# Will this change to a Trainium2 kernel pass its check?

The kernel runs 3 model parts in a row (aimv2, helium, llama1b) on the 8 cores of one Trainium2 chip. It is written with Tile and Bass and kept as a source tree under src/, which a build step joins into one file. The check builds it, runs it in the instruction-level simulator with the race detector on, and compares the outputs with a reference. The source before the change passes.

## The change

~~~diff
--- a/src/common/arena.py
+++ b/src/common/arena.py
@@ -18,7 +18,7 @@
 assert RECEIVE_END <= SLAB
 AIMV2 = SimpleNamespace(
     rows=(0, 1, 2, 3), q=4, k=5, v=6, table=7,
-    scores=(0, 1, 2, 3), weights=(4, 7), mix=(5, 6), project=(7, 1, 2, 3),
+    scores=(0, 1, 2, 3), weights=(4, 7), mix=(5, 6), project=(3, 1, 2, 3),
     gate=(4, 4, 6, 4), up=(5, 5, 7, 5), hidden=(0, 1), third=(4, 4, 6, 4), down=((6, 7), (2, 3), (2, 3), (2, 3)),
     fold=(2, 6, 2, 2), out=(2, 3, 3, 3),
 )
--- a/src/common/gains.py
+++ b/src/common/gains.py
@@ -1,21 +1,19 @@
 from src.common import arena
-from src.common.arena import wide
 from src.common.types import BF16, P
 RAW = {
     "entry": ("aimv2_g_a", 2, 4),
     "first": ("aimv2_g_m", 8, 1),
     "second": ("helium_g_a", 2, 8),
-    "third": ("llama1b_g_a", 8, 2),
+    "third": ("llama1b_g_a", 1, 16),
 }
 GROUPS = (("entry", "first"), ("second", "third"))
 class Gains:
     def __init__(self, arena_, at, end):
         self.raw = {}
-        self.raw["entry"], early = self.place(arena_, "entry", arena.HIDDEN1, arena.HIDDEN1_END)
-        self.raw["second"], _ = self.place(arena_, "second", early, arena.HIDDEN1_END)
-        for name in ("first", "third"):
-            self.raw[name], at = self.place(arena_, name, at, end)
-        self.end = at
+        self.raw["entry"], self.end = self.place(arena_, "entry", at, end)
+        at = arena.HIDDEN1
+        for name in ("first", "second", "third"):
+            self.raw[name], at = self.place(arena_, name, at, arena.HIDDEN1_END)
     def place(self, arena_, name, at, end):
         _, rows, step = RAW[name]
         return arena_.place(f"gain_{name}", [rows, step * P], BF16, at, end)
@@ -26,17 +24,18 @@
 def turn(k, number, which):
     nc, bank, columns, ident = k.nc, k.bank[number], getattr(k.consts, f"gains{which}"), k.consts.ident
     k.take(k.pe, number)
-    at = 0
+    at, total = 0, columns.shape[1]
     for name in GROUPS[which - 1]:
         _, rows, step = RAW[name]
         raw = k.gains.raw[name]
         steps = raw[:].rearrange("a (p b) -> a b p", b=step)
         for b in range(step):
-            inst = nc.tensor.transpose(wide(bank)[:, at : at + rows], steps[:, b, :], ident[0:rows, 0:rows])
+            one = dict(start=at == 0, stop=at + rows == total)
+            inst = nc.tensor.matmul(bank[:, at : at + rows], steps[:, b, :], ident[0:rows, 0:rows], **one)
             at += rows
     mark = k.pe.add(inst)
     k.pe.over(*(k.gains.raw[name] for name in GROUPS[which - 1]))
     k.dve.wait(mark)
-    k.give(k.dve.add(nc.vector.tensor_copy(columns[:], wide(bank)[:, 0:at])), number, f"gains{which}")
+    k.give(k.dve.add(nc.vector.tensor_copy(columns[:], bank[:, 0:total])), number, f"gains{which}")
     k.dve.over(bank)
 
--- a/src/common/stream.py
+++ b/src/common/stream.py
@@ -4,7 +4,7 @@
         self.tc, self.nc = tc, tc.nc
         self.ring = [tc.alloc_semaphore(f"load{i}") for i in range(RING)]
         self.next = 0
-    def load(self, name, loads, queue="sync", after=()):
+    def load(self, name, loads, queue="sync", after=(), cap=None):
         done, count, engine = {}, {}, getattr(self.nc, queue)
         with self.tc.tile_critical(name=name, done=done):
             if after:
@@ -14,7 +14,7 @@
                 i = self.next % RING
                 self.next += 1
                 count[i] = count.get(i, 0) + 16
-                engine.dma_start(dst, src).then_inc(self.ring[i], 16)
+                engine.dma_start(dst, src, **({"max_dma_last_dim": cap} if cap else {})).then_inc(self.ring[i], 16)
                 done.setdefault((self.ring[i], count[i]), []).append(tensor[:])
 def pieces(tensor, dst, src, step):
     n = dst.shape[1]
--- a/src/helium/loads.py
+++ b/src/helium/loads.py
@@ -12,8 +12,9 @@
     loads = [(raw, raw[:], k.ins[name][:, :].rearrange("(t p) c -> p t c", p=P)) for raw, name in ((b.cosn, "helium_cos"), (b.sinn, "helium_sin"))]
     k.stream.load("load_angles", loads)
 def load_front(k, b, after):
-    low, high = rows(k, b, 0), rows(k, b, 1)
-    k.stream.load("load_helium", [*low, *high], after=after)
+    k.stream.load("load_helium", [*rows(k, b, 0), rows(k, b, 1)[0]], after=after)
+def load_upper(k, b, after):
+    k.stream.load("load_helium_up", rows(k, b, 1)[1:], after=after)
 def load_back(k, b, after):
     src = k.ins["helium_w_o"][:, :].rearrange("(k p) c -> p k c", p=P)
     k.stream.load("load_helium_o", pieces(b.wo, b.wo[:], src, 8), after=after)
--- a/src/helium/project.py
+++ b/src/helium/project.py
@@ -9,7 +9,6 @@
     by_tile = out.rearrange("p (i j) -> p j i", j=KT)
     for j in range(KT):
         inst = k.nc.tensor.matmul(by_tile[:, j, :], a.zR[t][:, j, :], b.own[:, rows], start=j == 0, stop=False)
-    k.pe.over(a.zR[t], b.own)
     return inst
 def parts(b, t, h, cols):
     mix = (b.mixa, b.mixb)[h][t]
@@ -19,7 +18,7 @@
     for j, number in enumerate(HALVES):
         inst = residual(k, a, b, t, k.bank[number][:, 0:P], slice(j * P // KT, (j + 1) * P // KT))
     k.pe.add(inst)
-    k.pe.over(*(k.bank[number] for number in HALVES))
+    k.pe.over(a.zR[t], b.own, *(k.bank[number] for number in HALVES))
 def run_second(k, b, t):
     for j, number in enumerate(HALVES):
         inst = matmul.accumulate(k.nc, k.bank[number][:, 0:P], parts(b, t, 0, slice(j * P, (j + 1) * P)), start=False, stop=False)
@@ -45,7 +44,7 @@
     for h in range(HEADS):
         inst = matmul.accumulate(nc, out, parts(b, t, h, slice(0, OUT)), start=False, stop=h == HEADS - 1)
     n = k.pe.add(inst)
-    k.pe.over(b.mixa[t], b.mixb[t], b.wo)
+    k.pe.over(b.mixa[t], b.mixb[t], b.wo, a.zR[t], b.own)
     k.act.wait(n)
     b.at["projected", t] = k.give(k.act.add(nc.scalar.copy(b.ys[t][:], out)), number)
     k.act.over(k.bank[number], b.ys[t])
--- a/src/helium/qkv.py
+++ b/src/helium/qkv.py
@@ -10,8 +10,8 @@
     received, z = z_tile(a, t)
     if part < 2:
         k.take(k.pe, RAW[t][part])
+    k.pe.wait(*(b.at.get(("added", min(part, 1), j)) for j in range(KT)))
     if part == 0:
-        k.pe.wait(*(b.at.get(("added", j)) for j in range(KT)))
         for h in range(HEADS):
             cols = slice(h * P, (h + 1) * P)
             inst = matmul.accumulate(nc, k.bank[first][:, cols], [(column(b.wqkv, j, h * P, P), z[:, j, :]) for j in range(KT)])
--- a/src/helium/weights.py
+++ b/src/helium/weights.py
@@ -1,31 +1,32 @@
 from src.common.types import ACT, ALU, P
-from src.helium.config import GAIN, HEADS, PAIR, TILES
+from src.helium.config import GAIN, HEADS, KT, PAIR, TILES
 Q = HEADS * P
 def column(w, j, c, n):
     m, u = divmod(j, PAIR)
     first, width = (0, Q) if c < Q else (c - c % P, P)
     at = PAIR * first + u * width + c - first
     return w[:, m, at : at + n]
-def scale(k, b, lane, half, tiles):
+def scale(k, b, lane, half, part, tiles):
     tensor = (b.wqkv, b.wtwin)[half]
     k.take(lane, "gains2")
     for i in tiles:
         m, u = divmod(i, PAIR)
         gain = GAIN + 2 * i + half
         g = k.consts.gains2[:, gain : gain + 1]
-        for w in (column(tensor, i, 0, Q), tensor[:, m, PAIR * Q :].rearrange("p (s u c) -> p s u c", s=2, u=PAIR)[:, :, u, :]):
-            if lane is k.act:
-                n = lane.add(k.nc.scalar.activation(w, w, ACT.Copy, scale=g))
-            else:
-                n = lane.add(k.nc.vector.tensor_scalar(w, w, g, None, ALU.mult))
-        b.at["scaled", half, i] = n
+        w = tensor[:, m, PAIR * Q :].rearrange("p (s u c) -> p s u c", s=2, u=PAIR)[:, :, u, :] if part else column(tensor, i, 0, Q)
+        if lane is k.act:
+            n = lane.add(k.nc.scalar.activation(w, w, ACT.Copy, scale=g))
+        else:
+            n = lane.add(k.nc.vector.tensor_scalar(w, w, g, None, ALU.mult))
+        b.at["scaled", half, part, i] = n
     lane.over(tensor)
-def add_up(k, b, pairs):
-    for m in pairs:
-        k.dve.wait(*(b.at.get(("scaled", half, PAIR * m + u)) for half in range(2) for u in range(PAIR)))
-        n = k.dve.add(k.nc.vector.tensor_tensor(b.wqkv[:, m, :], b.wqkv[:, m, :], b.wtwin[:, m, :], ALU.add))
+def add_up(k, b, part):
+    cols = (slice(0, PAIR * Q), slice(PAIR * Q, 2 * PAIR * Q))[part]
+    for m in range(KT // PAIR):
+        k.dve.wait(*(b.at.get(("scaled", half, part, PAIR * m + u)) for half in range(2) for u in range(PAIR)))
+        n = k.dve.add(k.nc.vector.tensor_tensor(b.wqkv[:, m, cols], b.wqkv[:, m, cols], b.wtwin[:, m, cols], ALU.add))
         for u in range(PAIR):
-            b.at["added", PAIR * m + u] = n
+            b.at["added", part, PAIR * m + u] = n
     k.dve.over(b.wqkv, b.wtwin)
 def twice(k, b):
     for i, raw in enumerate((b.cosn, b.sinn)):
--- a/src/llama1b/enter.py
+++ b/src/llama1b/enter.py
@@ -1,6 +1,6 @@
 from src.common import consts, norms
 from src.common.arena import LLAMA1B
-from src.common.types import ALU, CORES, P
+from src.common.types import ALU, P
 from src.llama1b.config import EPS, GAIN, KT, SEQS, STAT
 BANK = LLAMA1B.chain
 def pick(k, b, c):
@@ -16,14 +16,13 @@
     k.give(k.act.add(nc.scalar.copy(c.xs[:], bank[:, 0 : 2 * SEQS].rearrange("p (j c) -> p j c", j=2))), BANK)
     k.act.over(bank, c.xs)
 def send(k, c):
-    k.exchange.gather(c.xR[:], c.xs[:], "R p j c -> S p R j c")
+    k.exchange.gather(c.xR[:], c.xs[:], "R (i v) j c -> S (R i) v j c", v=KT // 2)
 def gain(k, c):
-    columns = k.consts.gains2[:, GAIN : GAIN + KT].rearrange("p (j r) -> p r j", j=2).unsqueeze(3).to_broadcast([P, CORES, 2, SEQS])
-    out = c.xg[:].rearrange("p (r j) b -> p r j b", j=2)[:, :, :, 0:SEQS]
+    columns = k.consts.gains2[:, GAIN : GAIN + KT].unsqueeze(2).to_broadcast([P, KT, SEQS])
+    x, out = c.xR[:].rearrange("p v j c -> p (v j) c"), c.xg[:, :, 0:SEQS]
     k.take(k.dve, "llama tables")
-    c.at["gained"] = k.dve.add(k.nc.vector.tensor_tensor(out, c.xR[:], columns, ALU.mult))
+    c.at["gained"] = k.dve.add(k.nc.vector.tensor_tensor(out, x, columns, ALU.mult))
     k.dve.over(c.xg)
-    x = c.xR[:].rearrange("p r j c -> p (r j) c")
     c.at["squared"] = k.dve.add(k.nc.vector.tensor_tensor(c.sq[:], x, x, ALU.mult))
     k.dve.over(c.xR, c.sq)
 def sums(k, c):
--- a/src/llama1b/loads.py
+++ b/src/llama1b/loads.py
@@ -6,17 +6,16 @@
     n = SEQS // 2
     both = [(c.kc[i], c.kc[i][:], src[:, i * n : (i + 1) * n]) for i in range(2)] if which == "k" else pieces(c.vc, c.vc[:], src, n)
     k.stream.load("load_cache", [both[i] for i in halves], after=after)
-def pairs(ap):
-    return ap.rearrange("(r p j) c -> p r (j c)", p=P, j=2)
+def together(ap):
+    return ap.rearrange("(p u) c -> p u c", p=P)
 def load_queries(k, c, after):
-    k.stream.load("load_llama1b", [(c.wq, c.wq[:].rearrange("p (r j) c -> p r (j c)", j=2), pairs(k.ins["llama1b_w_q"][:, :]))], after=after)
+    k.stream.load("load_llama1b", [(c.wq, c.wq[:], together(k.ins["llama1b_w_q"][:, :]))], after=after, cap=1024)
 def load_angles(k, c):
     raws = ((c.cosn, "cos"), (c.sinn, "sin"))
     k.stream.load("load_llama1b_a", [(raw, raw[:], k.ins[f"llama1b_{name}"][0:1, :].to_broadcast([P, 32])) for raw, name in raws])
 def load_front(k, c, after):
-    ins = k.ins
-    loads = [(c.wkv, c.wkv[:, :, i, :, :].rearrange("p r j c -> p r (j c)"), pairs(ins[f"llama1b_w_{name}"][:, :])) for i, name in enumerate("kv")]
-    k.stream.load("load_llama1b", loads, after=after)
+    loads = [(c.wkv, c.wkv[:, i, :, :], together(k.ins[f"llama1b_w_{name}"][:, :])) for i, name in enumerate("kv")]
+    k.stream.load("load_llama1b", loads, after=after, cap=512)
 def load_back(k, c, after):
     src = k.ins["llama1b_w_o"][:, :].rearrange("(k p) c -> p k c", p=P)
     k.stream.load("load_llama1b_o", pieces(c.wo, c.wo[:], src, 8), after=after)
--- a/src/llama1b/plan.py
+++ b/src/llama1b/plan.py
@@ -8,7 +8,7 @@
     "vc": ([P, SEQS, TILES, HEAD], BF16),
 }
 FRONT_A = {"wq": ([P, KT, HEADS * HEAD], BF16)}
-FRONT_B = {"wkv": ([P, CORES, 2, 2, HEAD], BF16)}
+FRONT_B = {"wkv": ([P, 2, KT, HEAD], BF16)}
 BACK = {"wo": ([P, KT, OUT], BF16)}
 EARLY = {
     "cosn": ([P, 32], BF16),
@@ -39,7 +39,7 @@
     "rsum": ([P, 3], F32),
     "rinv": ([P, 1], F32),
 }
-RECEIVE = {"xR": ([P, CORES, 2, SEQS], BF16), "mixR": ([P, CORES, 2, SEQS], BF16), "yN": ([SEQS, CORES, OUT], BF16)}
+RECEIVE = {"xR": ([P, KT // 2, 2, SEQS], BF16), "mixR": ([P, CORES, 2, SEQS], BF16), "yN": ([SEQS, CORES, OUT], BF16)}
 class Plan(Places):
     def __init__(self, arena_, work_at, receive_at):
         super().__init__(arena_, "l_")
--- a/src/llama1b/qkv.py
+++ b/src/llama1b/qkv.py
@@ -23,7 +23,7 @@
         k.take(k.pe, BANK)
         k.pe.wait(c.at["gained"])
     for first in range(part * KT // 2, (part + 1) * KT // 2, GROUPS):
-        for cols, weights in ((slice(0, q), lambda i: c.wq[:, i, :]), (slice(q, COLUMNS), lambda i: c.wkv[:, i // 2, :, i % 2, :])):
+        for cols, weights in ((slice(0, q), lambda i: c.wq[:, i, :]), (slice(q, COLUMNS), lambda i: c.wkv[:, :, i, :])):
             for g in range(GROUPS):
                 i, rows = first + g, slice(g * GROUP, (g + 1) * GROUP)
                 one = dict(start=i == g and cols.start == 0, stop=i >= KT - GROUPS and cols.start == q)
--- a/src/schedule.py
+++ b/src/schedule.py
@@ -58,7 +58,7 @@
     divide, weights = a_att.divide, a_att.weights
     project, send_x1 = a_project.run, a_project.send
     gain = lambda lane, w, tiles: (a_up.gains, a, lane, w, tiles)
-    scale = lambda lane, half, tiles: (h_weights.scale, b, lane, half, tiles)
+    scale = lambda lane, half, part, tiles: (h_weights.scale, b, lane, half, part, tiles)
     sq, up, sums, roots = a_up.squares, a_up.products, a_up.sums, a_up.roots
     halve, activate, multiply, turn, down, send_down = a_up.halve, a_up.activate, a_up.multiply, a_up.turn, a_down.run, a_down.send
     queries, keys, values = a_qkv.copy_queries, a_qkv.copy_keys, a_qkv.copy_values
@@ -71,17 +71,15 @@
         (divide, a, 2), (weights, a, 2), (warm, 6, 1), (copy, a, 2, act), (exponents, a, 0), (mix, a, 2), (send_mix, a, 2),
         (divide, a, 3), (weights, a, 3), (warm, 5, 2), (copy, a, 3, dve), (mix, a, 3),
         (gains.turn, 4, 2), (divide, a, 0), gain(dve, a.wg, range(1)), (warm, 4, 1),
-        (project, a, 1), (send_x1, a, 1), (send_mix, a, 3), (weights, a, 0), (copy, a, 0, act), gain(dve, a.wg, range(1, 5)), (warm, 4, 2), (mix, a, 0),
-        (project, a, 2), (send_x1, a, 2), (h_loads.load_front, b, [a.x1s[2]]), gain(dve, a.wg, range(5, 8)), gain(act, a.wu, range(4)), (warm, 4, 6),
+        (project, a, 1), (send_x1, a, 1), (h_loads.load_front, b, [a.x1s[1]]), (weights, a, 0), (copy, a, 0, act), gain(dve, a.wg, range(1, 5)), (warm, 4, 2), (mix, a, 0),
+        (project, a, 2), (send_x1, a, 2), gain(dve, a.wg, range(5, 8)), gain(act, a.wu, range(4)), (warm, 4, 6),
         (sq, a, 1, dve), gain(dve, a.wu, range(4, 8)),
         (up, a, 1, 0, range(4)), (sums, a, 1), (roots, a, 1), (up, a, 1, 0, range(4, 8)), (halve, a, 1), (activate, a, 1), (up, a, 1, 1), (multiply, a, 1),
-        (turn, a, 1), (down, a, 1, dve, act), (send_down, a, 1), (project, a, 3), (send_x1, a, 3), (send_mix, a, 0),
-        (sq, a, 2, dve), (up, a, 2, 0), (h_weights.twice, b), (sums, a, 2), (roots, a, 2), scale(dve, 0, range(3)), (halve, a, 2), (activate, a, 2),
-        (up, a, 2, 1), (sq, a, 3, act), scale(dve, 0, (3, 4)), (multiply, a, 2), (h_weights.angles, b, (4, 5)), (warm, 2, 3), (turn, a, 2),
-        scale(act, 1, range(4)), scale(dve, 0, (5, 6, 7)), (warm, 2, 1),
-        (a_fold.run, a, 1), (a_fold.send, a, 1), (h_loads.load_back, b, [a.ys[1]]), (project, a, 0), scale(dve, 1, (5, 6, 7)), (down, a, 2, act, act),
-        (send_down, a, 2), scale(act, 1, (4,)), (h_weights.add_up, b, (0, 1)), (up, a, 3, 0), (sums, a, 3), (roots, a, 3),
-        (h_weights.add_up, b, (3, 2)), (halve, a, 3), (activate, a, 3), (up, a, 3, 1), (send_x1, a, 0), (l_loads.load_queries, c, [a.ys[1]]), (multiply, a, 3), (warm, 7, 1),
+        (turn, a, 1), (down, a, 1, dve, act), (send_down, a, 1), (h_loads.load_upper, b, [a.dns[1]]),
+        (sq, a, 2, dve), (up, a, 2, 0), (h_weights.twice, b), (sums, a, 2), (roots, a, 2), scale(act, 1, 0, range(3)), scale(dve, 0, 0, range(3)), (halve, a, 2), (activate, a, 2),
+        (up, a, 2, 1), scale(dve, 0, 0, (3, 4)), (multiply, a, 2), (h_weights.angles, b, (4, 5)), (warm, 2, 2), (l_qkv.tables, c),
+        (a_fold.run, a, 1), (a_fold.send, a, 1), (turn, a, 2), scale(act, 1, 0, range(3, 8)), scale(dve, 0, 0, (5, 6, 7)), scale(dve, 0, 1, range(8)), (h_weights.add_up, b, 0),
+        (down, a, 2, act, act), (send_down, a, 2), (send_mix, a, 3), (send_mix, a, 0), scale(dve, 1, 1, range(8)), (h_weights.add_up, b, 1),
     ]
 def helium(k, a, b, c):
     act, dve = k.act, k.dve
@@ -91,33 +89,31 @@
     swap, values, table, rotate = h_qkv.swap, h_qkv.values, h_norm.table, h_qkv.rotate
     mix = lambda t, h: [(h_att.mix, b, t, h), (h_att.send, b, t, h)]
     return [
-        (sq, a, b, 0, act),
+        (sq, a, b, 0, act), (h_loads.load_back, b, [a.zR[0]]), (l_loads.load_front, c, [a.zR[0]]),
         (products, a, b, 0, 0), (rounded, b, 0, 0), (sums, b, 0), (roots, b, 0), (products, a, b, 0, 1), (swap, b, 0, 0),
         (products, a, b, 0, 2), (rounded, b, 0, 1), (rotate, b, 0, 0), (swap, b, 0, 1), (values, b, 0), (spread, b, 0), (table, b, 0), (rotate, b, 0, 1),
-        (warm, 4, 3),
-        (scores, b, 0, 0), (scores, b, 0, 1), (exponents, b, 0, 0), (exponents, b, 0, 1), (warm, 5, 5),
-        (divide, b, 0, 0), (divide, b, 0, 1), (weights, b, 0, 0, dve), (weights, b, 0, 1, act), (warm, 5, 1), *mix(0, 0), *mix(0, 1), (fold, a, 2), (send_z, a, 2), (turn, a, 3),
-        (down, a, 3, dve, act), (a_up.squares, a, 0, act), (up, a, 0, 0), (a_up.sums, a, 0), (a_up.roots, a, 0), (a_up.halve, a, 0), (a_up.activate, a, 0),
-        (up, a, 0, 1), (send_down, a, 3), (a_up.multiply, a, 0), (a_fold.all_rows, a, 1, act, 3),
+        (a_project.run, a, 3), (a_project.send, a, 3),
+        (scores, b, 0, 0), (scores, b, 0, 1), (exponents, b, 0, 0), (exponents, b, 0, 1), (fold, a, 2), (warm, 5, 2), (a_up.squares, a, 3, act),
+        (divide, b, 0, 0), (divide, b, 0, 1), (weights, b, 0, 0, dve), (weights, b, 0, 1, act), (warm, 5, 1), *mix(0, 0), *mix(0, 1), (send_z, a, 2), (l_loads.load_queries, c, [b.mixa[0]]),
+        (up, a, 3, 0), (a_up.sums, a, 3), (a_up.roots, a, 3), (a_up.halve, a, 3), (a_up.activate, a, 3), (up, a, 3, 1), (a_up.multiply, a, 3), (a_fold.all_rows, a, 1, act, 3),
         (h_project.run, a, b, 0),
-        (sq, a, b, 1, dve), (l_enter.pick, b, c), (l_enter.send, c), (l_loads.load_front, c, [c.xs]), (l_loads.load_cache, c, "k", [0, 1], [c.xs]), (products, a, b, 1, 0), (rounded, b, 1, 0), (sums, b, 1), (roots, b, 1),
+        (sq, a, b, 1, dve), (l_enter.pick, b, c), (l_enter.send, c), (l_loads.load_cache, c, "k", [0, 1], [c.xs]),
+        (turn, a, 3), (down, a, 3, dve, act), (send_down, a, 3), (products, a, b, 1, 0), (rounded, b, 1, 0), (sums, b, 1), (roots, b, 1),
         (products, a, b, 1, 1), (swap, b, 1, 0), (products, a, b, 1, 2), (rounded, b, 1, 1), (rotate, b, 1, 0), (swap, b, 1, 1), (values, b, 1),
-        (spread, b, 1), (table, b, 1), (rotate, b, 1, 1), (fold, a, 3), (send_z, a, 3),
-        (scores, b, 1, 0), (scores, b, 1, 1), (turn, a, 0), (l_qkv.tables, c),
-        (l_enter.gain, c), (l_loads.load_cache, c, "v", [0, 1], [c.xR]), (l_loads.load_back, c, [c.xR]), (exponents, b, 1, 0), (exponents, b, 1, 1),
+        (spread, b, 1), (table, b, 1), (rotate, b, 1, 1), (a_project.run, a, 0), (a_project.send, a, 0),
+        (scores, b, 1, 0), (scores, b, 1, 1), (exponents, b, 1, 0), (exponents, b, 1, 1), (a_up.squares, a, 0, act),
+        (l_enter.gain, c), (l_loads.load_cache, c, "v", [0, 1], [c.xR]), (l_loads.load_back, c, [c.xR]),
         (l_qkv.products, c, 0), (l_enter.sums, c), (l_enter.roots, c), (l_qkv.scale_tables, c), (divide, b, 1, 0), (divide, b, 1, 1),
-        (l_qkv.products, c, 1), (l_qkv.rotate, c), (weights, b, 1, 0, act), (weights, b, 1, 1, act), keys[0], keys[1], keys[2], *mix(1, 0), *mix(1, 1),
-        (l_scores.spread, c), keys[3], (l_scores.scores, c), (l_scores.exponents, c),
-        (sq, a, b, 2, dve), (products, a, b, 2, 0), (rounded, b, 2, 0), (products, a, b, 2, 1), (sums, b, 2), (roots, b, 2), (l_scores.divide, c),
-        (swap, b, 2, 0), (products, a, b, 2, 2), (l_mix.turn, c), (rounded, b, 2, 1), (rotate, b, 2, 0), (values, b, 2), (spread, b, 2), (swap, b, 2, 1), (table, b, 2),
-        (rotate, b, 2, 1),
-        (h_project.send, b, 0), (outputs.store_y0, a, 1), (outputs.store_y1, b, 0), (l_mix.values, c), (scores, b, 2, 0), (scores, b, 2, 1), (l_mix.lift, c), (l_mix.send, c), (exponents, b, 2, 0),
-        (down, a, 0, act, act), (a_fold.turn_rows, a, 2, 1), (send_down, a, 0), (exponents, b, 2, 1), (divide, b, 2, 0),
-        (weights, b, 2, 0, act), (divide, b, 2, 1), (a_fold.copy_rows, a, 2, dve, 1), *mix(2, 0), (weights, b, 2, 1, dve),
-        (warm, 2, 1), *mix(2, 1), (warm, 2, 1),
-        (h_project.run, a, b, 1), (h_project.send, b, 1), (outputs.store_y0, a, 2),
-        (l_project.run, b, c), (outputs.send_y2, c), (fold, a, 0), (h_project.run_first, a, b, 2), (h_project.run_second, b, 2), (a_fold.rows, a, 0), (a_fold.send_rows, a, 0),
-        (h_project.run_half, b, 2, 0), (h_project.send_half, b, 0), (h_project.run_half, b, 2, 1), (h_project.send_half, b, 1),
+        (l_qkv.products, c, 1), (l_qkv.rotate, c), (weights, b, 1, 0, act), (weights, b, 1, 1, act), (fold, a, 3), (send_z, a, 3), *mix(1, 0), *mix(1, 1),
+        keys[0], keys[1], (l_scores.spread, c), keys[2], keys[3], (l_scores.scores, c), (l_scores.exponents, c),
+        (up, a, 0, 0), (a_up.sums, a, 0), (a_up.roots, a, 0), (l_scores.divide, c), (a_up.halve, a, 0), (a_up.activate, a, 0), (up, a, 0, 1), (l_mix.turn, c),
+        (sq, a, b, 2, dve), (products, a, b, 2, 0), (rounded, b, 2, 0), (l_mix.values, c), (a_up.multiply, a, 0), (products, a, b, 2, 1), (sums, b, 2), (roots, b, 2),
+        (swap, b, 2, 0), (l_mix.lift, c), (l_mix.send, c), (products, a, b, 2, 2), (rounded, b, 2, 1), (rotate, b, 2, 0), (values, b, 2), (spread, b, 2), (swap, b, 2, 1), (table, b, 2),
+        (rotate, b, 2, 1), (turn, a, 0), (h_project.send, b, 0), (outputs.store_y0, a, 1), (outputs.store_y1, b, 0),
+        (scores, b, 2, 0), (scores, b, 2, 1), (exponents, b, 2, 0), (down, a, 0, act, act), (send_down, a, 0), (exponents, b, 2, 1), (divide, b, 2, 0), (divide, b, 2, 1),
+        (h_project.run, a, b, 1), (weights, b, 2, 0, act), (weights, b, 2, 1, dve), *mix(2, 0), *mix(2, 1), (h_project.send, b, 1),
+        (a_fold.all_rows, a, 2, dve, 1), (outputs.store_y0, a, 2), (l_project.run, b, c), (outputs.send_y2, c), (fold, a, 0), (a_fold.rows, a, 0), (a_fold.send_rows, a, 0),
+        (h_project.run_first, a, b, 2), (h_project.run_second, b, 2), (h_project.run_half, b, 2, 0), (h_project.send_half, b, 0), (h_project.run_half, b, 2, 1), (h_project.send_half, b, 1),
         (a_fold.all_rows, a, 3, dve, 0), (outputs.close,), (outputs.store_last, a, b, c),
     ]
 
~~~

## Review

Nothing has been examined yet apart from the change itself. The change moves the gain tiles, the aimv2 project bank of row 0 and the order of steps. What does src/common/arena.py place where, and which offsets bound HIDDEN1?

~~~text
$ cat -n src/common/arena.py | sed -n '1,80p'
1	from types import SimpleNamespace
2	from src.common.types import BF16, F32, P
3	SLAB = 207 * 1024
4	BANKS = 8
5	K = 1024
6	ENTRY, ENTRY_KEYS, ENTRY_END = 0, 16 * K, 24 * K
7	WEIGHTS1, WEIGHTS1_END = 24 * K, 49 * K
8	WORK1, WORK1_END = 49 * K, 88 * K
9	SOFTMAX1 = WORK1
10	HEADS1 = WORK1 + 8 * K
11	HIDDEN1, HIDDEN1_END = WORK1 + 12 * K, WORK1 + 12 * K + 7040
12	DOWN1 = WORK1_END - 11 * K
13	WEIGHTS2, WEIGHTS2_END = 88 * K, 112 * K
14	TWIN2, TWIN2_END = WEIGHTS2 + 8 * K, WEIGHTS2 + 16 * K
15	WORK2, WORK2_END = 112 * K, 132 * K
16	CONSTS, CONSTS_END = 132 * K, 136 * K
17	RECEIVE, RECEIVE_END = 136 * K, 206 * K
18	assert RECEIVE_END <= SLAB
19	AIMV2 = SimpleNamespace(
20	    rows=(0, 1, 2, 3), q=4, k=5, v=6, table=7,
21	    scores=(0, 1, 2, 3), weights=(4, 7), mix=(5, 6), project=(7, 1, 2, 3),
22	    gate=(4, 4, 6, 4), up=(5, 5, 7, 5), hidden=(0, 1), third=(4, 4, 6, 4), down=((6, 7), (2, 3), (2, 3), (2, 3)),
23	    fold=(2, 6, 2, 2), out=(2, 3, 3, 3),
24	)
25	HELIUM = SimpleNamespace(
26	    norm=(1, 0), raw=((6, 7), (6, 7), (4, 5)), swapped=(4, 5, 7), scores=((6, 7), (6, 7), (4, 5)), weights=(0, 1), project=(2, 5), halves=(7, 6),
27	)
28	LLAMA1B = SimpleNamespace(chain=3, qkv=2, past=2, values=2, keys=(6, 4, 5, 2))
29	class Arena:
30	    def __init__(self, nc, stack):
31	        self.nc = nc
32	        self.slab = stack.enter_context(nc.sbuf_tensor("slab", [P, SLAB // 2], BF16))
33	        self.base = nc.sbuf_base - SLAB
34	        self.bank = [stack.enter_context(nc.psum_tensor(f"bank{i}", [P, 512], F32)) for i in range(BANKS)]
35	        self.used = {}
36	    def place(self, name, shape, dtype, at, end=SLAB):
37	        size = 2 if dtype == BF16 else 4
38	        for n in shape[1:]:
39	            size *= n
40	        assert at % 64 == 0 and at + size <= end, (name, at, size, end)
41	        tensor = self.nc.alloc_sbuf_tensor_at(name, list(shape), dtype, offset=self.base + at)
42	        self.used[name] = (at, at + size)
43	        return tensor, -(-(at + size) // 64) * 64
44	    def lay(self, places, at, end, prefix=""):
45	        out = {}
46	        for name, (shape, dtype) in places.items():
47	            out[name], at = self.place(prefix + name, shape, dtype, at, end)
48	        return out, at
49	def wide(bank):
50	    return bank.bitcast(BF16)
~~~

Arena offsets are printed: HIDDEN1 spans 7040 bytes from WORK1 plus 12 K. Hazards so far: gain tiles against later tiles at HIDDEN1, and the reordered loads. What order of steps and which Gains placement stands in src/schedule.py?

~~~text
$ cat -n src/schedule.py | sed -n '1,80p'
1	from contextlib import ExitStack
2	from src import outputs
3	from src.aimv2 import attention as a_att
4	from src.aimv2 import fold as a_fold
5	from src.aimv2 import loads as a_loads
6	from src.aimv2 import mlp_down as a_down
7	from src.aimv2 import mlp_up as a_up
8	from src.aimv2 import norm as a_norm
9	from src.aimv2 import plan as a_plan
10	from src.aimv2 import project as a_project
11	from src.aimv2 import qkv as a_qkv
12	from src.common import arena, consts, exchange, gains
13	from src.common.core import Core
14	from src.common.play import CUT, play
15	from src.common.warm import warm
16	from src.helium import attention as h_att
17	from src.helium import loads as h_loads
18	from src.helium import norm as h_norm
19	from src.helium import plan as h_plan
20	from src.helium import project as h_project
21	from src.helium import qkv as h_qkv
22	from src.helium import weights as h_weights
23	from src.llama1b import cache as l_cache
24	from src.llama1b import enter as l_enter
25	from src.llama1b import loads as l_loads
26	from src.llama1b import mix as l_mix
27	from src.llama1b import plan as l_plan
28	from src.llama1b import project as l_project
29	from src.llama1b import qkv as l_qkv
30	from src.llama1b import scores as l_scores
31	def run(tc, ins, outs):
32	    with ExitStack() as stack:
33	        k = Core(tc, ins, outs, stack)
34	        a = a_plan.Plan(k.arena)
35	        b = h_plan.Plan(k.arena, a.receive_end)
36	        c = l_plan.Plan(k.arena, b.work_end, b.receive_end)
37	        k.gains = gains.Gains(k.arena, k.consts.end, arena.CONSTS_END)
38	        with exchange.opened(tc, a.received + b.received + c.received, 32) as k.exchange, tc.manual_schedule():
39	            play(k, "enter", enter(k, a, b, c))
40	            play(k, "aimv2", aimv2(k, a, b, c))
41	            play(k, "helium", helium(k, a, b, c))
42	def enter(k, a, b, c):
43	    dve = k.dve
44	    turn, copy, squares = a_norm.turn, a_norm.copy, a_norm.squares
45	    return [
46	        (a_loads.load_entry, a),
47	        (consts.first,), (warm, 7, 3), CUT,
48	        (consts.rest,), (h_weights.constants, b), CUT,
49	        (a_loads.load_mlp, a), (a_loads.load_own, a), (h_project.load_own, b), (h_loads.load_angles, b), (l_loads.load_angles, c),
50	        (warm, 7, 4), (turn, a, 0), (copy, a, 0, dve), (squares, a, 0), (warm, 7, 3), CUT,
51	        (gains.turn, 7, 1), (warm, 7, 1), CUT,
52	        (turn, a, 1), (copy, a, 1, dve), (squares, a, 1), (turn, a, 2), (copy, a, 2, dve), (squares, a, 2), (warm, 7, 1),
53	        (turn, a, 3), (copy, a, 3, dve), (squares, a, 3), (warm, 7, 4), (a_norm.roots, a),
54	    ]
55	def aimv2(k, a, b, c):
56	    act, dve = k.act, k.dve
57	    scores, exponents, copy, mix, send_mix = a_att.scores, a_att.exponents, a_att.copy, a_att.mix, a_att.send
58	    divide, weights = a_att.divide, a_att.weights
59	    project, send_x1 = a_project.run, a_project.send
60	    gain = lambda lane, w, tiles: (a_up.gains, a, lane, w, tiles)
61	    scale = lambda lane, half, tiles: (h_weights.scale, b, lane, half, tiles)
62	    sq, up, sums, roots = a_up.squares, a_up.products, a_up.sums, a_up.roots
63	    halve, activate, multiply, turn, down, send_down = a_up.halve, a_up.activate, a_up.multiply, a_up.turn, a_down.run, a_down.send
64	    queries, keys, values = a_qkv.copy_queries, a_qkv.copy_keys, a_qkv.copy_values
65	    return [
66	        (a_qkv.gains_qk, a), (a_qkv.gains_v, a), (a_norm.diagonals, a), (a_qkv.products_qk, a),
67	        (a_qkv.products_v, a, range(6)), (queries, a, 1, 1), (keys, a), (queries, a, 2, 2),
68	        (scores, a, 1), (a_qkv.products_v, a, (6, 7)), (scores, a, 2), (scores, a, 3), (exponents, a, 1), (values, a),
69	        (queries, a, 0, 1), (scores, a, 0), (exponents, a, 2),
70	        (warm, 4, 2), (divide, a, 1), (weights, a, 1), (exponents, a, 3), (warm, 5, 2), (copy, a, 1, dve), (mix, a, 1), (send_mix, a, 1),
71	        (divide, a, 2), (weights, a, 2), (warm, 6, 1), (copy, a, 2, act), (exponents, a, 0), (mix, a, 2), (send_mix, a, 2),
72	        (divide, a, 3), (weights, a, 3), (warm, 5, 2), (copy, a, 3, dve), (mix, a, 3),
73	        (gains.turn, 4, 2), (divide, a, 0), gain(dve, a.wg, range(1)), (warm, 4, 1),
74	        (project, a, 1), (send_x1, a, 1), (send_mix, a, 3), (weights, a, 0), (copy, a, 0, act), gain(dve, a.wg, range(1, 5)), (warm, 4, 2), (mix, a, 0),
75	        (project, a, 2), (send_x1, a, 2), (h_loads.load_front, b, [a.x1s[2]]), gain(dve, a.wg, range(5, 8)), gain(act, a.wu, range(4)), (warm, 4, 6),
76	        (sq, a, 1, dve), gain(dve, a.wu, range(4, 8)),
77	        (up, a, 1, 0, range(4)), (sums, a, 1), (roots, a, 1), (up, a, 1, 0, range(4, 8)), (halve, a, 1), (activate, a, 1), (up, a, 1, 1), (multiply, a, 1),
78	        (turn, a, 1), (down, a, 1, dve, act), (send_down, a, 1), (project, a, 3), (send_x1, a, 3), (send_mix, a, 0),
79	        (sq, a, 2, dve), (up, a, 2, 0), (h_weights.twice, b), (sums, a, 2), (roots, a, 2), scale(dve, 0, range(3)), (halve, a, 2), (activate, a, 2),
80	        (up, a, 2, 1), (sq, a, 3, act), scale(dve, 0, (3, 4)), (multiply, a, 2), (h_weights.angles, b, (4, 5)), (warm, 2, 3), (turn, a, 2),
~~~

The old order is printed up to the aimv2 list; Gains receives k.consts.end and CONSTS_END; before the change first and third lie there, entry and second at HIDDEN1. The order of steps comes from lists handed to play. How does src/common/play.py cut them into critical sections, and what can end one?

~~~text
$ cat -n src/common/play.py | sed -n '1,21p'
1	CUT = "cut"
2	OUTSIDE = ("send", "store", "load", "close")
3	def play(k, name, steps):
4	    inside, count = [], 0
5	    def flush():
6	        nonlocal count
7	        if inside:
8	            with k.section(f"{name}{count}"):
9	                for fn, *args in inside:
10	                    fn(k, *args)
11	            inside.clear()
12	            count += 1
13	    for step in steps:
14	        if step == CUT:
15	            flush()
16	        elif step[0].__name__.split("__")[-1].startswith(OUTSIDE):
17	            flush()
18	            step[0](k, *step[1:])
19	        else:
20	            inside.append(step)
21	    flush()
~~~

The sections end at each send, store, load or close step. The change moves the gain tiles. At which offsets do the aimv2 tiles lie that share HIDDEN1, and which receive buffers come after?

~~~text
$ cat -n src/aimv2/plan.py | sed -n '1,71p'
1	from src.aimv2.config import HIDDEN, KT, PARTS, STEP, TILES, TOKENS
2	from src.common import arena
3	from src.common.places import Places, per
4	from src.common.types import BF16, CORES, F32, P
5	ENTRY = {
6	    **per(TILES, "x", [P, KT * P], BF16),
7	    **per(2, "junk", [P, KT * P], BF16),
8	    "diag": ([P, 2, TILES, P], BF16),
9	    "table": ([P, TOKENS], F32),
10	}
11	TURNED = {"hT": ([P, KT, TOKENS], BF16)}
12	SQUARES = per(TILES, "sq", [P, KT, P], BF16)
13	WEIGHTS = {
14	    **per(PARTS, "w1", [P, 2, STEP, P], BF16),
15	    "w1v": ([P, KT, P], BF16),
16	    "wo": ([P, KT, P], BF16),
17	    "wg": ([P, KT, HIDDEN], BF16),
18	    "wu": ([P, KT, HIDDEN], BF16),
19	    "wd": ([P, 3, KT * P], BF16),
20	}
21	SOFTMAX = {**per(TILES, "P", [P, TOKENS], BF16), **per(TILES, "PT", [P, TILES, P], BF16)}
22	HEADS = {
23	    "qT": ([P, TOKENS], BF16),
24	    "kT": ([P, TOKENS], BF16),
25	    "v": ([P, TILES, P], BF16),
26	}
27	ROWS = {
28	    **per(2, "tanh", [P, HIDDEN], F32),
29	    **per(2, "gate", [P, HIDDEN], F32),
30	    **per(2, "hid", [P, HIDDEN], BF16),
31	}
32	WORK = {
33	    "xs": ([P, TILES, P], BF16),
34	    **per(TILES, "mixs", [P, P], BF16),
35	    **per(TILES, "x1f", [P, P], F32),
36	    **per(TILES, "x1s", [P, P], BF16),
37	    **per(TILES, "ys", [P, P], BF16),
38	    **per(TILES, "yn", [P, P], BF16),
39	    "ssq": ([P, TILES], F32),
40	    "r": ([P, TILES], F32),
41	    "high": ([P, TILES], BF16),
42	    "low": ([P, TILES], F32),
43	    **per(TILES, "nmax", [P, 1], F32),
44	    **per(TILES, "rsum", [P, 1], F32),
45	    **per(TILES, "rinv", [P, 1], F32),
46	    **per(TILES, "mean", [P, 1], F32),
47	    **per(TILES, "rh", [P, 1], F32),
48	    **per(TILES, "c", [P, 1], F32),
49	}
50	DOWN = {**per(TILES, "dns", [P, KT, P], BF16), **per(TILES, "hidT", [P, 3, P], BF16)}
51	RECEIVE = {
52	    **per(TILES, "mixR", [P, CORES, P], BF16),
53	    **per(TILES, "x1R", [P, CORES, P], BF16),
54	    **per(TILES, "dnR", [P, CORES, P], BF16),
55	    **per(TILES - 1, "zR", [P, CORES, P], BF16),
56	    **per(TILES, "yN", [P, CORES, P], BF16),
57	}
58	class Plan(Places):
59	    def __init__(self, arena_):
60	        super().__init__(arena_, "a_")
61	        self.at = {}
62	        self.lay(ENTRY, arena.ENTRY, arena.ENTRY_KEYS)
63	        self.lay(TURNED, arena.ENTRY_KEYS, arena.ENTRY_END)
64	        self.lay(SQUARES, arena.ENTRY_KEYS, arena.ENTRY_END)
65	        self.lay(WEIGHTS, arena.WEIGHTS1, arena.WEIGHTS1_END)
66	        self.lay(SOFTMAX, arena.SOFTMAX1, arena.HEADS1)
67	        self.lay(HEADS, arena.HEADS1, arena.HIDDEN1)
68	        self.lay(ROWS, arena.HIDDEN1, arena.HIDDEN1_END)
69	        self.lay(WORK, arena.HIDDEN1_END, arena.DOWN1)
70	        self.lay(DOWN, arena.DOWN1, arena.WORK1_END)
71	        self.receive_end = self.receive(RECEIVE, arena.RECEIVE, arena.RECEIVE_END)
~~~

Which helium tiles lie over which aimv2 offsets in src/helium/plan.py?

~~~text
$ cat -n src/helium/plan.py | sed -n '1,53p'
1	from src.common import arena
2	from src.common.places import Places, per
3	from src.common.types import BF16, CORES, F32, P
4	from src.helium.config import COLUMNS, HEADS, KT, OUT, OUT_KT, PAIR, TILES
5	WEIGHTS = {
6	    "wqkv": ([P, KT // PAIR, PAIR * COLUMNS], BF16),
7	    "wtwin": ([P, KT // PAIR, PAIR * COLUMNS], BF16),
8	    "wo": ([P, OUT_KT, OUT], BF16),
9	}
10	WORK = {
11	    "cosn": ([P, TILES, 64], BF16),
12	    "sinn": ([P, TILES, 64], BF16),
13	    "twice": ([P, 2, TILES, 64, 2], BF16),
14	    "angles": ([P, 2, TILES * P], BF16),
15	    "onesf": ([P, P], F32),
16	    "qkT": ([P, HEADS + 1, TILES * P], BF16),
17	    "v": ([P, TILES, P], BF16),
18	    "own": ([P, OUT // KT], BF16),
19	    **per(TILES, "diag", [P, P], F32),
20	    **per(2, "qkb", [P, 3 * P], BF16),
21	    **per(TILES, "mixsa", [P, P], BF16),
22	    **per(TILES, "mixsb", [P, P], BF16),
23	    **per(TILES - 1, "ys", [P, OUT], BF16),
24	    **per(2, "half", [P, P], BF16),
25	    **per(TILES, "mean", [P, 1], F32),
26	    **per(TILES, "r", [P, 1], F32),
27	    **per(TILES, "rq", [P, 1], F32),
28	    **per(TILES * HEADS, "shift", [P, 1], F32),
29	    **per(TILES * HEADS, "nmax", [P, 1], F32),
30	    **per(TILES * HEADS, "rsum", [P, 1], F32),
31	    **per(TILES * HEADS, "rinv", [P, 1], F32),
32	}
33	SOFTMAX = {**per(3, "P", [P, TILES * P], BF16), **per(3, "PT", [P, TILES, P], BF16)}
34	FOURTH = {"P3": ([P, TILES * P], BF16), "PT3": ([P, TILES, P], BF16)}
35	SQUARES = per(2, "sq", [P, KT, P], BF16)
36	ROTARY = {"turnA": ([P, 3, P], F32), "turnB": ([P, 3, P], F32)}
37	KEYS = {"turnK": ([P, P], F32)}
38	RECEIVE = {
39	    **per(TILES, "mixa", [P, CORES, P], BF16),
40	    **per(TILES, "mixb", [P, CORES, P], BF16),
41	    **per(TILES - 1, "yN", [P, CORES, OUT], BF16),
42	    **per(2, "halfN", [P, CORES, P], BF16),
43	}
44	class Plan(Places):
45	    def __init__(self, arena_, receive_at):
46	        super().__init__(arena_, "h_")
47	        self.at = {}
48	        self.lay(WEIGHTS, arena.WEIGHTS2, arena.WEIGHTS2_END)
49	        self.work_end = self.lay({**WORK, **KEYS}, arena.WORK2, arena.WORK2_END)
50	        self.lay(ROTARY, self.lay(SOFTMAX, arena.SOFTMAX1, arena.HEADS1), arena.HEADS1)
51	        self.lay(FOURTH, arena.WEIGHTS1 + 6 * arena.K, arena.WEIGHTS1 + 8 * arena.K)
52	        self.lay(SQUARES, arena.HEADS1, arena.HIDDEN1)
53	        self.receive_end = self.receive(RECEIVE, receive_at, arena.RECEIVE_END)
~~~

Where do wq, wkv, wo, the cache tiles and the work tiles of src/llama1b/plan.py lie, and how large are they?

~~~text
$ cat -n src/llama1b/plan.py | sed -n '1,56p'
1	from src.common import arena
2	from src.common.places import Places, per
3	from src.common.types import BF16, CORES, F32, P
4	from src.llama1b.config import GROUP, HEAD, HEADS, KT, OUT, PAIRS, PAST, QUARTERS, ROWS, SEQS, TILES
5	CACHE = {
6	    **per(2, "kc", [P, SEQS // 2, TILES, HEAD], BF16),
7	    "keysT": ([P, PAIRS, PAST], BF16),
8	    "vc": ([P, SEQS, TILES, HEAD], BF16),
9	}
10	FRONT_A = {"wq": ([P, KT, HEADS * HEAD], BF16)}
11	FRONT_B = {"wkv": ([P, CORES, 2, 2, HEAD], BF16)}
12	BACK = {"wo": ([P, KT, OUT], BF16)}
13	EARLY = {
14	    "cosn": ([P, 32], BF16),
15	    "sinn": ([P, 32], BF16),
16	    "xs": ([P, 2, SEQS], BF16),
17	    "ownT": ([SEQS, QUARTERS, P], BF16),
18	    "mixq": ([P, QUARTERS, HEAD], BF16),
19	    "trigr": ([P, 2, 2, 32], F32),
20	}
21	TURN_A = {"turnA": ([P, HEADS + 1, HEAD], F32), "vnew": ([SEQS, HEAD], BF16)}
22	TURN_B = {"turnB": ([P, HEADS + 1, HEAD], F32), "knew": ([P, SEQS], BF16)}
23	TURNED = {"turned": ([P, HEADS + 1, HEAD], BF16)}
24	SPREAD = {
25	    "spread": ([P, PAIRS * GROUP], BF16),
26	    "trig": ([P, 2, 2, 32], F32),
27	    "vparts": ([P, HEAD], BF16),
28	}
29	TAIL = {
30	    "sq": ([P, KT, SEQS], BF16),
31	    "xg": ([P, KT, GROUP], BF16),
32	    "weights": ([P, PAST + SEQS], BF16),
33	    "weightsT": ([P, TILES, ROWS], BF16),
34	    "mixs": ([P, 2, SEQS], BF16),
35	    "ys": ([SEQS, OUT], BF16),
36	    "mean": ([P, 1], F32),
37	    "r": ([P, 1], F32),
38	    "nmax": ([P, 3], F32),
39	    "rsum": ([P, 3], F32),
40	    "rinv": ([P, 1], F32),
41	}
42	RECEIVE = {"xR": ([P, CORES, 2, SEQS], BF16), "mixR": ([P, CORES, 2, SEQS], BF16), "yN": ([SEQS, CORES, OUT], BF16)}
43	class Plan(Places):
44	    def __init__(self, arena_, work_at, receive_at):
45	        super().__init__(arena_, "l_")
46	        self.at = {}
47	        self.lay(CACHE, arena.ENTRY, arena.ENTRY_END)
48	        self.lay(FRONT_A, arena.TWIN2, arena.TWIN2_END)
49	        self.lay(SPREAD, self.lay(FRONT_B, arena.WEIGHTS1, arena.WEIGHTS1 + 4 * arena.K), arena.WEIGHTS1 + 6 * arena.K)
50	        self.lay(BACK, arena.RECEIVE, arena.RECEIVE + 8 * arena.K)
51	        self.lay(EARLY, work_at, arena.WORK2_END)
52	        rows = arena.HIDDEN1
53	        self.lay(TURN_A, rows, rows + 1408)
54	        self.lay(TURN_B, rows + 2 * 1408, rows + 3 * 1408)
55	        self.lay(TURNED, rows + 4 * 1408, rows + 4 * 1408 + 704)
56	        self.lay(TAIL, self.receive(RECEIVE, receive_at, arena.RECEIVE_END), arena.SLAB)
~~~

The plans show a.wo sharing bytes with helium P3 and PT3 at WEIGHTS1 plus 6 K, and aimv2 tanh, gate and hid sharing HIDDEN1 with llama turnA, vnew, turnB, knew and turned. The overlap at HIDDEN1 is an open hazard, since the up steps of row 0 now come after l_scores.exponents, and its multiply after l_mix.values. Which slot of tanh, gate and hid does each row use in src/aimv2/mlp_up.py, and what waits guard them?

~~~text
$ cat -n src/aimv2/mlp_up.py | sed -n '1,71p'
1	from src.aimv2.config import EPS, GAIN_M, HID, HIDDEN, KT, STAT, turn_of
2	from src.common import norms
3	from src.common.arena import AIMV2, wide
4	from src.common.types import ACT, ALU, P
5	GATE, UP, TURN = AIMV2.gate, AIMV2.up, AIMV2.hidden
6	def gains(k, p, lane, w, tiles):
7	    for i in tiles:
8	        g = k.consts.gains1[:, GAIN_M + i : GAIN_M + i + 1]
9	        if lane is k.act:
10	            n = lane.add(k.nc.scalar.activation(w[:, i, :], w[:, i, :], ACT.Copy, scale=g))
11	        else:
12	            n = lane.add(lane.engine.tensor_scalar(w[:, i, :], w[:, i, :], g, None, ALU.mult))
13	        p.at["gained", id(w), i] = n
14	    lane.over(w)
15	def squares(k, p, t, lane):
16	    p.at["squared", t] = norms.square(k, lane, p.sq[t][:], p.x1R[t][:])
17	    lane.over(p.x1R[t], p.sq[t])
18	def products(k, p, t, part, tiles=range(KT)):
19	    nc, (number, w) = k.nc, ((GATE[t], p.wg), (UP[t], p.wu))[part]
20	    bank = k.bank[number]
21	    if tiles[0] == 0:
22	        k.take(k.pe, number)
23	    for j in tiles:
24	        k.pe.wait(p.at.get(("gained", id(w), j)))
25	        inst = nc.tensor.matmul(bank[:, 0:HIDDEN], p.x1R[t][:, j, :], w[:, j, :], start=j == 0, stop=j == KT - 1)
26	    p.at["multiplied", t, part] = k.pe.add(inst)
27	    k.pe.over(p.x1R[t], w, bank)
28	def sums(k, p, t):
29	    p.at["summed", t] = norms.sums(k, TURN[turn_of(t) % 2], p.sq[t], STAT, p.at["squared", t])
30	def roots(k, p, t):
31	    p.at["rooted", t] = norms.root(k, TURN[turn_of(t) % 2], p.mean[t], p.rh[t], 4 * EPS, p.at["summed", t])
32	def halve(k, p, t):
33	    k.dve.wait(p.at["rooted", t])
34	    p.at["halved", t] = k.dve.add(k.nc.vector.scalar_tensor_tensor(p.c[t][:], p.rh[t][:], 2.0, p.rh[t][:], ALU.mult, ALU.mult))
35	    k.dve.over(p.rh[t], p.c[t])
36	def activate(k, p, t):
37	    nc, i = k.nc, turn_of(t) % 2
38	    gate = k.bank[GATE[t]]
39	    k.take(k.act, ("tanh", i))
40	    k.act.wait(p.at["multiplied", t, 0], p.at["rooted", t])
41	    n = k.act.add(nc.scalar.activation(p.tanh[i][:], gate[:, 0:HIDDEN], ACT.Tanh, scale=p.rh[t][:]))
42	    k.act.over(p.rh[t])
43	    k.take(k.dve, ("gate", i))
44	    k.dve.wait(n)
45	    n = k.dve.add(nc.vector.scalar_tensor_tensor(p.gate[i][:], p.tanh[i][:], 1.0, gate[:, 0:HIDDEN], ALU.add, ALU.mult))
46	    p.at["gated", t] = k.give(n, GATE[t], ("tanh", i))
47	    k.dve.over(gate, p.tanh[i], p.gate[i])
48	def multiply(k, p, t):
49	    nc, i = k.nc, turn_of(t) % 2
50	    up = k.bank[UP[t]]
51	    k.take(k.dve, ("hid", i))
52	    k.dve.wait(p.at["multiplied", t, 1], p.at["gated", t], p.at["halved", t])
53	    for j, (first, w) in enumerate(HID):
54	        cols = slice(first, first + w)
55	        n = k.dve.add(nc.vector.scalar_tensor_tensor(p.hid[i][:, cols], up[:, cols], p.c[t][:], p.gate[i][:, cols], ALU.mult, ALU.mult))
56	        p.at["hidden", t, j] = n
57	    k.give(n, UP[t], ("gate", i))
58	    k.dve.over(up, p.gate[i], p.c[t], p.hid[i])
59	def turn(k, p, t):
60	    nc, i = k.nc, turn_of(t) % 2
61	    for j, (first, w) in enumerate(HID):
62	        number = (TURN[i], TURN[1 - i], AIMV2.third[t])[j]
63	        out = wide(k.bank[number])[0:w, 0:P]
64	        k.take(k.pe, number)
65	        k.pe.wait(p.at["hidden", t, j])
66	        n = k.pe.add(nc.tensor.transpose(out, p.hid[i][:, first : first + w], k.consts.ident[:]))
67	        k.act.wait(n)
68	        p.at["turned", t, j] = k.give(k.act.add(nc.scalar.copy(p.hidT[t][0:w, j, :], out)), number)
69	        k.act.over(k.bank[number], p.hidT[t])
70	    k.give(n, ("hid", i))
71	    k.pe.over(p.hid[i])
~~~

Index turn_of stays open. The a.wo overlap with P3 is still open. Which step of src/helium/attention.py uses P3 and PT3, and with what index?

~~~text
$ cat -n src/helium/attention.py | sed -n '1,39p'
1	from src.common import attention
2	from src.common.arena import HELIUM
3	from src.common.types import P
4	from src.helium.config import HEADS
5	def slot(t, h):
6	    return (t * HEADS + h) % 4
7	def scores(k, b, t, h):
8	    nc, number, i, keys = k.nc, HELIUM.scores[t][h], t * HEADS + h, (t + 1) * P
9	    bank = k.bank[number]
10	    k.take(k.pe, number)
11	    k.pe.wait(b.at["rotated", t])
12	    nc.tensor.matmul(bank[:, 0:keys], b.qkT[:, h, t * P : keys], b.qkT[:, HEADS, 0:keys], start=True, stop=False)
13	    b.at["scored", i] = k.pe.add(nc.tensor.matmul(bank[:, t * P : keys], k.consts.ident[:], k.consts.causal[:], start=False, stop=True))
14	    k.pe.over(b.qkT, bank)
15	def exponents(k, b, t, h):
16	    number, i, keys = HELIUM.scores[t][h], t * HEADS + h, (t + 1) * P
17	    k.take(k.act, ("P", slot(t, h)))
18	    scale = (b.rq[t], b.at["scale", t], b.shift[i])
19	    b.at["powered", i] = attention.exponents(k, number, keys, b.nmax[i], b.P[slot(t, h)], b.rsum[i], b.at["scored", i], scale)
20	    k.act.over(b.rq[t])
21	def divide(k, b, t, h):
22	    i = t * HEADS + h
23	    b.at["divided", i] = attention.divide(k, (t + 1) * P, b.P[slot(t, h)], b.rsum[i], b.rinv[i], b.at["powered", i])
24	def weights(k, b, t, h, lane):
25	    number, i, keys, s = HELIUM.weights[h], t * HEADS + h, (t + 1) * P, slot(t, h)
26	    n = attention.turn(k, number, keys, b.P[s], b.at.get(("divided", i)))
27	    k.give(n, ("P", s))
28	    k.take(lane, ("PT", s))
29	    b.at["copied", i] = attention.copy(k, number, keys, b.PT[s], n, lane)
30	def mix(k, b, t, h):
31	    number, i, s = HELIUM.scores[t][h], t * HEADS + h, slot(t, h)
32	    bank = k.bank[number]
33	    n = attention.mix(k, number, (t + 1) * P, b.v, b.PT[s], b.at["copied", i], b.at["scaled", t])
34	    k.give(n, ("PT", s))
35	    k.act.wait(n)
36	    k.give(k.act.add(k.nc.scalar.copy((b.mixsa, b.mixsb)[h][t][:], bank[:, 0:P])), number)
37	    k.act.over(bank, (b.mixsa, b.mixsb)[h][t])
38	def send(k, b, t, h):
39	    k.exchange.gather((b.mixa, b.mixb)[h][t][:], (b.mixsa, b.mixsb)[h][t][:], "R p c -> S p R c")
~~~

These lines show P3 as slot (2t+h) mod 4, so step b 1 1 fills P3 after project of row 0. Open: h_project.run of row 1 takes bank 5 while scores b 2 1 may hold it. Where does src/common/attention.py take and give the score bank?

~~~text
$ cat -n src/common/attention.py | sed -n '1,47p'
1	from src.common import matmul, softmax
2	from src.common.arena import wide
3	from src.common.types import ALU, P
4	def exponents(k, number, keys, nmax, weights, total, scored, scale=None):
5	    nc, bank = k.nc, k.bank[number]
6	    k.dve.wait(scored)
7	    n = k.dve.add(softmax.negated_max(nc, nmax[:], bank[:, 0:keys]))
8	    factor, shift = 1.0, nmax
9	    if scale:
10	        factors, ready, shift = scale
11	        k.dve.wait(n, ready)
12	        n = k.dve.add(nc.vector.tensor_scalar(shift[:], nmax[:], factors[:], None, ALU.mult))
13	        k.dve.over(nmax, factors)
14	        factor = factors[:]
15	    k.act.wait(n)
16	    n = k.act.add(softmax.exponents(nc, weights[:, 0:keys], bank[:, 0:keys], shift[:], total[:], factor))
17	    k.act.over(bank, shift, weights, total)
18	    return k.give(n, number)
19	def turned(bank, keys):
20	    return wide(bank)[:, 0:keys].rearrange("p (j c) -> p j c", c=P)
21	def divide(k, keys, weights, total, inverse, powered):
22	    k.dve.wait(powered)
23	    n = softmax.divide(k, weights[:, 0:keys], total[:], inverse[:])
24	    k.dve.over(weights, total, inverse)
25	    return n
26	def turn(k, number, keys, weights, divided):
27	    bank = k.bank[number]
28	    k.take(k.pe, number)
29	    k.pe.wait(divided)
30	    n = k.pe.add(matmul.turn_blocks(k.nc, turned(bank, keys), weights, k.consts.ident, matmul.even_blocks(keys // P)))
31	    k.pe.over(weights, bank)
32	    return n
33	def copy(k, number, keys, out, ready, lane):
34	    bank = k.bank[number]
35	    lane.wait(ready)
36	    src, dst = turned(bank, keys), out[:, 0 : keys // P, :]
37	    inst = k.nc.scalar.copy(dst, src) if lane is k.act else k.nc.vector.tensor_copy(dst, src)
38	    n = k.give(lane.add(inst), number)
39	    lane.over(bank, out)
40	    return n
41	def mix(k, number, keys, values, weights, *ready):
42	    k.take(k.pe, number)
43	    k.pe.wait(*ready)
44	    pairs = [(values[:, j, :], weights[:, j, :]) for j in range(keys // P)]
45	    n = k.pe.add(matmul.accumulate(k.nc, k.bank[number][:, 0:P], pairs))
46	    k.pe.over(weights, values, k.bank[number])
47	    return n
~~~

These lines show that exponents gives the score bank back, so bank 5 is free for h_project.run. In which order do the aimv2 rows index their slots?

~~~text
$ grep -rnE 'k\.(take|give|wait_for)\(|ORDER =|number = |number, ' src/aimv2
src/aimv2/norm.py:46:    k.take(k.pe, number)
src/aimv2/norm.py:53:    p.at["tabled"] = k.give(k.act.add(k.nc.scalar.copy(p.table[:], bank[:, 0:TOKENS])), number)
src/aimv2/config.py:3:ORDER = (1, 2, 3, 0)
src/aimv2/project.py:6:    nc, number, bank = k.nc, AIMV2.project[t], k.bank[AIMV2.project[t]]
src/aimv2/project.py:8:    k.take(k.pe, number)
src/aimv2/project.py:15:    k.give(k.dve.add(nc.vector.tensor_copy(p.x1f[t][:], out)), number)
src/aimv2/fold.py:6:    nc, number, bank = k.nc, AIMV2.fold[t], k.bank[AIMV2.fold[t]]
src/aimv2/fold.py:8:    k.take(k.pe, number)
src/aimv2/fold.py:13:    k.give(n, number)
src/aimv2/fold.py:19:    k.take(k.pe, number)
src/aimv2/fold.py:30:    k.give(lane.add(inst), number)
src/aimv2/fold.py:36:    nc, number, bank = k.nc, AIMV2.out[t], k.bank[AIMV2.out[t]]
src/aimv2/fold.py:38:    k.take(k.pe, number)
src/aimv2/fold.py:43:    k.give(k.act.add(nc.scalar.copy(p.yn[t][:], out)), number)
src/aimv2/attention.py:6:    k.take(k.pe, AIMV2.scores[t])
src/aimv2/attention.py:13:    number = AIMV2.scores[t]
src/aimv2/attention.py:14:    p.at["powered", t] = attention.exponents(k, number, TOKENS, p.nmax[t], p.P[t], p.rsum[t], p.at["scored", t])
src/aimv2/attention.py:18:    number = AIMV2.weights[turn_of(t) % 2]
src/aimv2/attention.py:19:    p.at["turned", t] = attention.turn(k, number, TOKENS, p.P[t], p.at["divided", t])
src/aimv2/attention.py:21:    number = AIMV2.weights[turn_of(t) % 2]
src/aimv2/attention.py:22:    p.at["copied", t] = attention.copy(k, number, TOKENS, p.PT[t], p.at["turned", t], lane)
src/aimv2/attention.py:24:    number = AIMV2.mix[turn_of(t) % 2]
src/aimv2/attention.py:26:    n = attention.mix(k, number, TOKENS, p.v, p.PT[t], p.at["copied", t], p.at["v"])
src/aimv2/attention.py:28:    k.give(k.act.add(k.nc.scalar.copy(p.mixs[t][:], bank[:, 0:P])), number)
src/aimv2/mlp_down.py:6:    k.take(k.pe, *numbers)
src/aimv2/mlp_down.py:18:                k.give(lane.add(copy(p.dns[t][:, 4 * g : 4 * g + 4, :], slices)), number)
src/aimv2/mlp_up.py:19:    nc, (number, w) = k.nc, ((GATE[t], p.wg), (UP[t], p.wu))[part]
src/aimv2/mlp_up.py:22:        k.take(k.pe, number)
src/aimv2/mlp_up.py:39:    k.take(k.act, ("tanh", i))
src/aimv2/mlp_up.py:43:    k.take(k.dve, ("gate", i))
src/aimv2/mlp_up.py:46:    p.at["gated", t] = k.give(n, GATE[t], ("tanh", i))
src/aimv2/mlp_up.py:51:    k.take(k.dve, ("hid", i))
src/aimv2/mlp_up.py:57:    k.give(n, UP[t], ("gate", i))
src/aimv2/mlp_up.py:62:        number = (TURN[i], TURN[1 - i], AIMV2.third[t])[j]
src/aimv2/mlp_up.py:64:        k.take(k.pe, number)
src/aimv2/mlp_up.py:68:        p.at["turned", t, j] = k.give(k.act.add(nc.scalar.copy(p.hidT[t][0:w, j, :], out)), number)
src/aimv2/mlp_up.py:70:    k.give(n, ("hid", i))
src/aimv2/qkv.py:23:    k.take(pe, Q, K)
src/aimv2/qkv.py:36:        k.take(pe, V)
src/aimv2/qkv.py:50:    k.give(mark, Q)
(42 lines in all)
~~~

ORDER puts row 0 in slot 1, apart from vnew. Another overlap is a.sq with llama vc: the v load now stands between squares and sums of row 0. What sizes do src/llama1b/config.py give?

~~~text
$ cat -n src/llama1b/config.py | sed -n '1,13p'
1	SEQS, WIDTH, HEAD, HEADS, PAST = 16, 2048, 64, 4, 512
2	KT = 16
3	TILES = PAST // 128
4	PAIRS = SEQS // 2
5	QUARTERS = 4
6	COLUMNS = (HEADS + 2) * HEAD
7	ROWS = SEQS * HEADS
8	GROUPS, GROUP = 4, 32
9	OUT = 256
10	EPS = 1e-06
11	SCALE = 0.125
12	GAIN = 16
13	STAT = 2
~~~

These lines show PAST 512, hence TILES 4. Does sums in src/common/norms.py read the sq tile given to it, or something computed earlier?

~~~text
$ cat -n src/common/norms.py | sed -n '1,29p'
1	from src.common import matmul
2	from src.common.types import ACT, ALU
3	def square_rows(nc, junk, ssq, x, width):
4	    return nc.scalar.activation(junk, x, ACT.Square, scale=width**-0.5, accum_out=ssq)
5	def add_eps(engine, out, mean, eps):
6	    return engine.tensor_scalar(out, mean, eps, None, ALU.add)
7	def inverse_root(k, r, shifted):
8	    exponent = k.consts.exponent[0 : r.shape[0], 0 : r.shape[1]]
9	    return k.nc.gpsimd.tensor_tensor(r, shifted, exponent, ALU.pow)
10	def square(k, lane, sq, x):
11	    if lane is k.act:
12	        return lane.add(k.nc.scalar.activation(sq, x, ACT.Square))
13	    return lane.add(k.nc.vector.tensor_tensor(sq, x, x, ALU.mult))
14	def sums(k, number, sq, stat, squared):
15	    bank, column, rows = k.bank[number], k.consts.stat[:, stat : stat + 1], sq.shape[2]
16	    k.take(k.pe, number)
17	    k.pe.wait(squared)
18	    n = k.pe.add(matmul.accumulate(k.nc, bank[0:rows, 0:1], [(sq[:, j, :], column) for j in range(sq.shape[1])]))
19	    k.pe.over(sq, bank)
20	    return n
21	def root(k, number, mean, r, eps, summed):
22	    bank, rows = k.bank[number], mean.shape[0]
23	    k.dve.wait(summed)
24	    n = k.give(k.dve.add(add_eps(k.nc.vector, mean[:], bank[0:rows, 0:1], eps)), number)
25	    k.dve.over(bank)
26	    k.pool.wait(n)
27	    n = k.pool.add(inverse_root(k, r[:], mean[:]))
28	    k.pool.over(mean, r)
29	    return n
~~~

norms.sums reads the sq tile on the PE. Tile a.sq 0 lies at 16 K to 18 K. Before vc stand kc twice 8*4*64*2 = 4096 bytes and keysT 8*512*2 = 8192 bytes, so vc starts at 16 K. Does the check report the read of sq 0 after the v load?

## Verdict

1. The change reorders loads and steps, splits scaling and adding, moves gain tiles and regroups llama rows.
2. Decisive risk: src/aimv2/plan.py places sq 0 at ENTRY_KEYS, 16 K, with 8*128*2 = 2048 bytes. src/llama1b/plan.py places vc after 4096+4096+8192 = 16384 bytes, so on the same start.
3. Before, squares and sums of row 0 both preceded the v load. Now squares of row 0 stands before l_enter.gain and load_cache v, and a_up.sums of row 0 stands after l_scores.exponents. Tile orders the load after the square's write, and the PE then reads vc bytes as sq 0 (norms.sums). It fires.
4. Slot reuse: ORDER (1, 2, 3, 0) gives row 0 slot 1, whose tanh lies past vnew. Closed.
5. Helium P3 on a.wo: slot 3 is filled by exponents b 1 1, after both late projects. Closed.
6. Bank 5: attention.exponents gives it before h_project.run of row 1. Closed.
7. Gains: 256+2048+4096 bytes fit 7040.
8. Open: library support for the new gather pattern and max_dma_last_dim was not read; likely sound.

Forecast: bad read.

## The check

~~~text
tile_stack_aimv2_helium_llama1b.py: 45 modules, 1735 lines
E   concourse.bass_interp.WorkerFailure: Worker process crashed during simulation: 1 (exit code 1), 3 (exit code 1), 4 (exit code 1), 6 (exit code 1), 7 (exit code 1), 8 (exit code 1)
E   Worker 1 raised RuntimeError: Attempt to read data for sbuf tensor timed_kernel/a_sq0_118 (id: 31) accessed memory that's potentially conflicting with
E     - timed_kernel/l_vc_307 (debug: Some(OpDebugInfo(OpDebugInfoData { op_name: None, tensorizer_id: None, filename: Some("tile_stack_aimv2_helium_llama1b.py"), lineno: Some(56), bass_funcname: Some("common_arena__Arena.place"), kernel_name: Some("test_tile_stack_aimv2_helium_llama1b:timed_kernel"), 
E    [len(self.mem_ids) = 255]
E   caused by RuntimeError: in instruction I-2069: OpDebugInfo(OpDebugInfoData { op_name: None, tensorizer_id: None, filename: Some("tile_stack_aimv2_helium_llama1b.py"), lineno: Some(303), bass_funcname: Some("common_matmul__accumulate"), kernel_name: Some("test_tile_stack_aimv2_helium_llama1b:timed_kernel"), 
E   (The other workers' errors are in this exception's `raised`, and on stderr.)
1 failed
~~~

## Finding the cause

The check answered yes: the message names a_sq0 and l_vc at an instruction of matmul accumulate. Which lines of the changed schedule hold squares of row 0, the v load, and sums and roots of row 0, and is bank 1 free between them?

~~~text
$ cat -n src/schedule.py | sed -n '84,118p'
84	def helium(k, a, b, c):
85	    act, dve = k.act, k.dve
86	    scores, exponents, divide, weights, keys = h_att.scores, h_att.exponents, h_att.divide, h_att.weights, l_cache.steps(k, c)
87	    up, turn, down, send_down, fold, send_z = a_up.products, a_up.turn, a_down.run, a_down.send, a_fold.run, a_fold.send
88	    sq, products, sums, roots, rounded, spread = h_norm.squares, h_qkv.products, h_norm.sums, h_norm.roots, h_qkv.rounded, h_norm.spread
89	    swap, values, table, rotate = h_qkv.swap, h_qkv.values, h_norm.table, h_qkv.rotate
90	    mix = lambda t, h: [(h_att.mix, b, t, h), (h_att.send, b, t, h)]
91	    return [
92	        (sq, a, b, 0, act), (h_loads.load_back, b, [a.zR[0]]), (l_loads.load_front, c, [a.zR[0]]),
93	        (products, a, b, 0, 0), (rounded, b, 0, 0), (sums, b, 0), (roots, b, 0), (products, a, b, 0, 1), (swap, b, 0, 0),
94	        (products, a, b, 0, 2), (rounded, b, 0, 1), (rotate, b, 0, 0), (swap, b, 0, 1), (values, b, 0), (spread, b, 0), (table, b, 0), (rotate, b, 0, 1),
95	        (a_project.run, a, 3), (a_project.send, a, 3),
96	        (scores, b, 0, 0), (scores, b, 0, 1), (exponents, b, 0, 0), (exponents, b, 0, 1), (fold, a, 2), (warm, 5, 2), (a_up.squares, a, 3, act),
97	        (divide, b, 0, 0), (divide, b, 0, 1), (weights, b, 0, 0, dve), (weights, b, 0, 1, act), (warm, 5, 1), *mix(0, 0), *mix(0, 1), (send_z, a, 2), (l_loads.load_queries, c, [b.mixa[0]]),
98	        (up, a, 3, 0), (a_up.sums, a, 3), (a_up.roots, a, 3), (a_up.halve, a, 3), (a_up.activate, a, 3), (up, a, 3, 1), (a_up.multiply, a, 3), (a_fold.all_rows, a, 1, act, 3),
99	        (h_project.run, a, b, 0),
100	        (sq, a, b, 1, dve), (l_enter.pick, b, c), (l_enter.send, c), (l_loads.load_cache, c, "k", [0, 1], [c.xs]),
101	        (turn, a, 3), (down, a, 3, dve, act), (send_down, a, 3), (products, a, b, 1, 0), (rounded, b, 1, 0), (sums, b, 1), (roots, b, 1),
102	        (products, a, b, 1, 1), (swap, b, 1, 0), (products, a, b, 1, 2), (rounded, b, 1, 1), (rotate, b, 1, 0), (swap, b, 1, 1), (values, b, 1),
103	        (spread, b, 1), (table, b, 1), (rotate, b, 1, 1), (a_project.run, a, 0), (a_project.send, a, 0),
104	        (scores, b, 1, 0), (scores, b, 1, 1), (exponents, b, 1, 0), (exponents, b, 1, 1), (a_up.squares, a, 0, act),
105	        (l_enter.gain, c), (l_loads.load_cache, c, "v", [0, 1], [c.xR]), (l_loads.load_back, c, [c.xR]),
106	        (l_qkv.products, c, 0), (l_enter.sums, c), (l_enter.roots, c), (l_qkv.scale_tables, c), (divide, b, 1, 0), (divide, b, 1, 1),
107	        (l_qkv.products, c, 1), (l_qkv.rotate, c), (weights, b, 1, 0, act), (weights, b, 1, 1, act), (fold, a, 3), (send_z, a, 3), *mix(1, 0), *mix(1, 1),
108	        keys[0], keys[1], (l_scores.spread, c), keys[2], keys[3], (l_scores.scores, c), (l_scores.exponents, c),
109	        (up, a, 0, 0), (a_up.sums, a, 0), (a_up.roots, a, 0), (l_scores.divide, c), (a_up.halve, a, 0), (a_up.activate, a, 0), (up, a, 0, 1), (l_mix.turn, c),
110	        (sq, a, b, 2, dve), (products, a, b, 2, 0), (rounded, b, 2, 0), (l_mix.values, c), (a_up.multiply, a, 0), (products, a, b, 2, 1), (sums, b, 2), (roots, b, 2),
111	        (swap, b, 2, 0), (l_mix.lift, c), (l_mix.send, c), (products, a, b, 2, 2), (rounded, b, 2, 1), (rotate, b, 2, 0), (values, b, 2), (spread, b, 2), (swap, b, 2, 1), (table, b, 2),
112	        (rotate, b, 2, 1), (turn, a, 0), (h_project.send, b, 0), (outputs.store_y0, a, 1), (outputs.store_y1, b, 0),
113	        (scores, b, 2, 0), (scores, b, 2, 1), (exponents, b, 2, 0), (down, a, 0, act, act), (send_down, a, 0), (exponents, b, 2, 1), (divide, b, 2, 0), (divide, b, 2, 1),
114	        (h_project.run, a, b, 1), (weights, b, 2, 0, act), (weights, b, 2, 1, dve), *mix(2, 0), *mix(2, 1), (h_project.send, b, 1),
115	        (a_fold.all_rows, a, 2, dve, 1), (outputs.store_y0, a, 2), (l_project.run, b, c), (outputs.send_y2, c), (fold, a, 0), (a_fold.rows, a, 0), (a_fold.send_rows, a, 0),
116	        (h_project.run_first, a, b, 2), (h_project.run_second, b, 2), (h_project.run_half, b, 2, 0), (h_project.send_half, b, 0), (h_project.run_half, b, 2, 1), (h_project.send_half, b, 1),
117	        (a_fold.all_rows, a, 3, dve, 0), (outputs.close,), (outputs.store_last, a, b, c),
118	    ]
~~~

The lines around the v load are being opened. Which lines of src/ place or use sq tiles and the cache loads, and which readers of the sq tiles stand outside squares and sums?

~~~text
$ grep -rnE '\.sq\b|\.sq\[|"sq"|\.vc\b|def load_cache|SQUARES|norm = |norm=|NORM|HELIUM\.norm' src
src/aimv2/plan.py:12:SQUARES = per(TILES, "sq", [P, KT, P], BF16)
src/aimv2/plan.py:64:        self.lay(SQUARES, arena.ENTRY_KEYS, arena.ENTRY_END)
src/aimv2/mlp_up.py:16:    p.at["squared", t] = norms.square(k, lane, p.sq[t][:], p.x1R[t][:])
src/aimv2/mlp_up.py:17:    lane.over(p.x1R[t], p.sq[t])
src/aimv2/mlp_up.py:29:    p.at["summed", t] = norms.sums(k, TURN[turn_of(t) % 2], p.sq[t], STAT, p.at["squared", t])
src/outputs.py:14:    early = a.mixR + a.x1R + a.dnR + a.zR + b.mixa + b.mixb + b.yN[:1] + [c.xR, c.mixR, *c.kc, c.vc, c.wo, c.wq, c.wkv, b.wo]
src/common/arena.py:26:    norm=(1, 0), raw=((6, 7), (6, 7), (4, 5)), swapped=(4, 5, 7), scores=((6, 7), (6, 7), (4, 5)), weights=(0, 1), project=(2, 5), halves=(7, 6),
src/llama1b/mix.py:37:            inst = nc.tensor.matmul(mix[32 * q : 32 * q + HEADS, block(g)], weights, c.vc[:, b, t, :], start=False, stop=last)
src/llama1b/mix.py:39:    pe.over(c.vnew, c.ownT, c.weightsT, c.vc)
src/llama1b/plan.py:30:    "sq": ([P, KT, SEQS], BF16),
src/llama1b/enter.py:26:    c.at["squared"] = k.dve.add(k.nc.vector.tensor_tensor(c.sq[:], x, x, ALU.mult))
src/llama1b/enter.py:27:    k.dve.over(c.xR, c.sq)
src/llama1b/enter.py:32:    squares = c.sq[:].rearrange("p j b -> p (j b)")
src/llama1b/enter.py:34:    k.pe.over(c.sq, bank)
src/llama1b/enter.py:40:    n = k.dve.add(k.nc.vector.scalar_tensor_tensor(c.sq[:], squares, EPS / KT / consts.STAT[STAT], own, ALU.add, ALU.mult, accum_out=c.mean[:]))
src/llama1b/enter.py:42:    k.dve.over(bank, c.sq)
src/llama1b/loads.py:4:def load_cache(k, c, which, halves, after):
src/llama1b/loads.py:7:    both = [(c.kc[i], c.kc[i][:], src[:, i * n : (i + 1) * n]) for i in range(2)] if which == "k" else pieces(c.vc, c.vc[:], src, n)
src/helium/norm.py:7:    sq = b.sq[t % 2]
src/helium/norm.py:8:    k.take(lane, ("sq", t % 2))
src/helium/norm.py:12:    b.at["summed", t] = n = norms.sums(k, HELIUM.norm[t % 2], b.sq[t % 2], STAT, b.at["squared", t])
src/helium/norm.py:13:    k.give(n, ("sq", t % 2))
src/helium/norm.py:15:    b.at["rooted", t] = norms.root(k, HELIUM.norm[t % 2], b.mean[t], b.r[t], EPS, b.at["summed", t])
src/helium/norm.py:23:    number = HELIUM.norm[t % 2]
src/helium/plan.py:35:SQUARES = per(2, "sq", [P, KT, P], BF16)
src/helium/plan.py:52:        self.lay(SQUARES, arena.HEADS1, arena.HIDDEN1)
src/helium/qkv.py:64:        number = HELIUM.norm[t % 2]
~~~

The readers of sq are being listed. Does check.log show the same pair of tensors for each worker that raised?

~~~text
$ grep -rnE 'Attempt to read|RaceCondition|SemaphoreRace|Worker [0-9] raised|conflicting' check.log
33:RuntimeError: Attempt to read data for sbuf tensor timed_kernel/a_sq0_118 (id: 31) accessed memory that's potentially conflicting with
53:RuntimeError: Attempt to read data for sbuf tensor timed_kernel/a_sq0_118 (id: 31) accessed memory that's potentially conflicting with
73:RuntimeError: Attempt to read data for sbuf tensor timed_kernel/a_sq0_118 (id: 31) accessed memory that's potentially conflicting with
93:RuntimeError: Attempt to read data for sbuf tensor timed_kernel/a_sq0_118 (id: 31) accessed memory that's potentially conflicting with
113:RuntimeError: Attempt to read data for sbuf tensor timed_kernel/a_sq0_118 (id: 31) accessed memory that's potentially conflicting with
133:RuntimeError: Attempt to read data for sbuf tensor timed_kernel/a_sq0_118 (id: 31) accessed memory that's potentially conflicting with
150:E   Worker 1 raised RuntimeError: Attempt to read data for sbuf tensor timed_kernel/a_sq0_118 (id: 31) accessed memory that's potentially conflicting with
~~~

The log gives a_sq0 in each of the seven matching lines. The grep over src shows a_up.sums as the reader of aimv2 sq. Does the kernel pass once sums and roots of row 0 precede the v load?

The message names a read of a_sq0 that meets bytes of l_vc, at a matmul of matmul.accumulate. src/aimv2/plan.py line 64 lays sq 0 from ENTRY_KEYS, 16 K; src/llama1b/plan.py lays vc after kc (4096 bytes twice) and keysT (8192 bytes), so also from 16 K. In the changed src/schedule.py the squares of row 0 write sq 0 at line 104, load_cache of v overwrites it at line 105, and a_up.sums reads it at line 109 through src/common/norms.py line 18. Tile orders the three in that program order, so the values of sq 0 are gone. Before the change squares and sums of row 0 both stood ahead of the v load. The split of the two across the load in the helium list set this off.

~~~diff
--- a/src/schedule.py
+++ b/src/schedule.py
@@ -101,12 +101,12 @@
         (turn, a, 3), (down, a, 3, dve, act), (send_down, a, 3), (products, a, b, 1, 0), (rounded, b, 1, 0), (sums, b, 1), (roots, b, 1),
         (products, a, b, 1, 1), (swap, b, 1, 0), (products, a, b, 1, 2), (rounded, b, 1, 1), (rotate, b, 1, 0), (swap, b, 1, 1), (values, b, 1),
         (spread, b, 1), (table, b, 1), (rotate, b, 1, 1), (a_project.run, a, 0), (a_project.send, a, 0),
-        (scores, b, 1, 0), (scores, b, 1, 1), (exponents, b, 1, 0), (exponents, b, 1, 1), (a_up.squares, a, 0, act),
+        (scores, b, 1, 0), (scores, b, 1, 1), (exponents, b, 1, 0), (exponents, b, 1, 1), (a_up.squares, a, 0, act), (a_up.sums, a, 0), (a_up.roots, a, 0),
         (l_enter.gain, c), (l_loads.load_cache, c, "v", [0, 1], [c.xR]), (l_loads.load_back, c, [c.xR]),
         (l_qkv.products, c, 0), (l_enter.sums, c), (l_enter.roots, c), (l_qkv.scale_tables, c), (divide, b, 1, 0), (divide, b, 1, 1),
         (l_qkv.products, c, 1), (l_qkv.rotate, c), (weights, b, 1, 0, act), (weights, b, 1, 1, act), (fold, a, 3), (send_z, a, 3), *mix(1, 0), *mix(1, 1),
         keys[0], keys[1], (l_scores.spread, c), keys[2], keys[3], (l_scores.scores, c), (l_scores.exponents, c),
-        (up, a, 0, 0), (a_up.sums, a, 0), (a_up.roots, a, 0), (l_scores.divide, c), (a_up.halve, a, 0), (a_up.activate, a, 0), (up, a, 0, 1), (l_mix.turn, c),
+        (up, a, 0, 0), (l_scores.divide, c), (a_up.halve, a, 0), (a_up.activate, a, 0), (up, a, 0, 1), (l_mix.turn, c),
         (sq, a, b, 2, dve), (products, a, b, 2, 0), (rounded, b, 2, 0), (l_mix.values, c), (a_up.multiply, a, 0), (products, a, b, 2, 1), (sums, b, 2), (roots, b, 2),
         (swap, b, 2, 0), (l_mix.lift, c), (l_mix.send, c), (products, a, b, 2, 2), (rounded, b, 2, 1), (rotate, b, 2, 0), (values, b, 2), (spread, b, 2), (swap, b, 2, 1), (table, b, 2),
         (rotate, b, 2, 1), (turn, a, 0), (h_project.send, b, 0), (outputs.store_y0, a, 1), (outputs.store_y1, b, 0),
~~~

The build accepts the order, since bank 1 is free between the rotation of helium row 1 and its weights; sq 0 is then read before vc is loaded. The error on a_sq0 goes away and the kernel likely passes; a further fault hidden behind this one stays possible.

~~~text
tile_stack_aimv2_helium_llama1b.py: 45 modules, 1735 lines
Relative error of output 0 in the simulator: 3.684e-03
Relative error of output 1 in the simulator: 6.046e-03
Relative error of output 2 in the simulator: 7.658e-03
1 passed
~~~

The fix was run again with one part left out at a time (lines of the changed kernel):
- src/schedule.py:104: needed; without it: E   KeyError: ('rooted', 0)
- src/schedule.py:109: needed; without it: E   concourse.bass_interp.WorkerFailure: Worker process crashed during simulation: 1 (exit code 1), 2 (exit code 1), 3 (exit code 1), 4 (exit code 1), 5 (exit code 1), 6 (exit code 1), 7 (exit code 1)

## Why

In src/aimv2/plan.py, sq 0 starts at 16 K. In src/llama1b/plan.py, vc follows kc (4096 bytes twice) and keysT (8192 bytes), so it starts there too. The changed src/schedule.py squares row 0 at line 104, loads vc at line 105, and calls a_up.sums at line 109, which reads sq 0 after the load has replaced its bytes. The first check reported a read of a_sq0 conflicting with l_vc. With sums and roots of row 0 moved together to line 104, the check passed; these runs do not separate the two moves. With line 109 left as changed, the simulation crashed again, but its printed line names no tile. In these versions, the kernel passed where the squares and the only sums of row 0 stood before the v load, and failed where a sums of row 0 came after it.

Read before the verdict: src/common/arena.py:1-80, src/schedule.py:1-80, src/common/play.py:1-21, src/aimv2/plan.py:1-71, src/helium/plan.py:1-53, src/llama1b/plan.py:1-56, src/aimv2/mlp_up.py:1-71, src/helium/attention.py:1-39, src/common/attention.py:1-47, src/llama1b/config.py:1-13, src/common/norms.py:1-29.
